# Will this change to a Trainium2 kernel pass its check?

The kernel runs 3 model parts in a row (beit, qwen317, starcoder3) on the 8 cores of one Trainium2 chip. It is written with Tile and Bass and kept as a source tree under src/, which a build step joins into one file. The check builds it, runs it in the instruction-level simulator with the race detector on, and compares the outputs with a reference. The source before the change passes.

## The change

~~~diff
--- a/src/beit/load.py
+++ b/src/beit/load.py
@@ -6,7 +6,7 @@
 X = (0, 1, 5, 6, 7)
 SEMS = ("b_pre", "b_ga", "b_own")
 OWN = 7 * 16
-MIXED = (("a_in", 80),)
+MIXED = (("a_sent", 80),)
 def first_loads(k):
     x, wq = k.ins["beit_x"], k.sb("b_wqkv")
     tiles = [(k.sb("b_x")[:, i, :], x[i * 128 : (i + 1) * 128, :], None) for i in range(TILES)]
--- a/src/common/mlp.py
+++ b/src/common/mlp.py
@@ -1,7 +1,7 @@
 from src.common import exchange, stream
 from src.common.kit import ACT, BF
 CHUNKS, CHUNK = 3, 256
-SEMS = ("m_o", "m_u", "m_s", "m_h", "m_t", "m_e", "m_d", "m_ed", "m_ea", "p_sent")
+SEMS = ("m_o", "m_u", "m_s", "m_h", "m_t", "m_e", "m_d", "m_ed", "m_ea", "p_sent", "p_sent0", "p_sent1")
 REMOTE = ("p_in0", "p_in1", "p_in2", "p_in3", "p_in4", "p_in5")
 ROWS = [("m_hid", (128, 2, 6, 128), BF), ("m_silu", (128, 2, CHUNK), BF)]
 FIRST_BANK = 2
@@ -66,8 +66,6 @@
     empty(k, k.nc.scalar, M, a, 1)
 def empty(k, engine, M, a, odd):
     s = k.sem
-    if M.sent:
-        engine.wait_ge(s["p_sent"], M.sent)
     for c in range(odd, M.chunks, 2):
         engine.wait_ge(s["m_d"], M.first + M.chunks * a + c + 1)
         out, ps = k.sb(M.part)[:, a, c * 512 : (c + 1) * 512], k.bank(4 + c % 4 if c else FIRST_BANK)
@@ -86,5 +84,5 @@
     nc, s, n = k.nc.gpsimd, k.sem, M.first + M.chunks * (a + 1)
     nc.wait_ge(s["m_ed"], n // 2)
     nc.wait_ge(s["m_ea"], n // 2)
-    exchange.scatter(k, k.sb(M.recv)[:, a, :], k.sb(M.part)[:, a, :], "R (S q) c -> S (R q) c", f"p_in{M.half + a}", "p_sent")
+    exchange.scatter(k, k.sb(M.recv)[:, a, :], k.sb(M.part)[:, a, :], "R (S q) c -> S (R q) c", f"p_in{M.half + a}", "p_sent" if M.half else f"p_sent{a}")
 
--- a/src/qwen/load.py
+++ b/src/qwen/load.py
@@ -17,10 +17,10 @@
     assert len(out) == BEIT_WDOWN - FILL
     return out
 def loads(k):
-    normed, handed, added, joined = (("h_in0", 16),), (("y_in0", 16),), (("o_in0", 16),), (("h2_in0", 16),)
-    out = [gate_up(k, 0, 1, MIXED), (k.sb("q_wo")[:], rows(k, "qwen317_w_o"), normed), gate_up(k, 1, 0, handed), gate_up(k, 1, 1, handed)]
+    normed, handed, mixed = (("h_sent", 32),), (("y_sent", 64),), (("o_sent0", 16),)
+    out = [gate_up(k, 0, 1, MIXED), (k.sb("q_wo")[:], rows(k, "qwen317_w_o"), MIXED), gate_up(k, 1, 0, normed), gate_up(k, 1, 1, handed)]
     down = rows(k, "qwen317_w_down")
-    out += [(k.sb("q_wdown")[:, m, :], down[:, m, :], (handed, handed, handed, added, added, joined)[m]) for m in range(6)]
+    out += [(k.sb("q_wdown")[:, m, :], down[:, m, :], handed if m < 3 else mixed) for m in range(6)]
     assert len(out) == END - BEIT_END
     return out
 def small_sp(k):
--- a/src/qwen/mlp.py
+++ b/src/qwen/mlp.py
@@ -7,7 +7,7 @@
 class M:
     arrived, gathered, input, tiles, order = "h2_in", "q_h2_all", "q_hx", FT, 0
     down, down_load, part, recv = "q_wdown", load.WDOWN, "q_part", "q_recv"
-    unit, half, first, chunks, blocks, sent = 0, 0, 0, 4, None, 32
+    unit, half, first, chunks, blocks = 0, 0, 0, 4, None
 def up_pe(k, u, at=None):
     nc, s, a, c = k.nc.tensor, k.sem, u // CHUNKS, u % CHUNKS
     if u == 0:
--- a/src/qwen/oproj.py
+++ b/src/qwen/oproj.py
@@ -4,7 +4,7 @@
 from src.common.kit import ACT, ADD, FREE, MUL
 from src.qwen import load
 from src.qwen.config import D, FT
-SEMS = ("x_o", "x_ed", "x_ea", "x_p", "x_d", "x_sq")
+SEMS = ("x_o", "x_ed", "x_ea", "x_p", "x_d", "x_sq", "o_sent0", "o_sent1")
 REMOTE = ("o_in0", "o_in1", "h2_in0", "h2_in1")
 def pe(k, a, c0=0, c1=4):
     nc, s = k.nc.tensor, k.sem
@@ -34,7 +34,7 @@
     nc, s = k.nc.gpsimd, k.sem
     nc.wait_ge(s["x_ed"], 2 * a + 2)
     nc.wait_ge(s["x_ea"], 2 * a + 2)
-    exchange.scatter(k, k.sb("q_recv_o")[:, a, :], k.sb("q_opart")[:, a, :], "R (S q) c -> S (R q) c", f"o_in{a}", "p_sent")
+    exchange.scatter(k, k.sb("q_recv_o")[:, a, :], k.sb("q_opart")[:, a, :], "R (S q) c -> S (R q) c", f"o_in{a}", f"o_sent{a}")
 def sums(k, a):
     return k.bank((0, 3)[a])
 def sum_pe(k, a):
--- a/src/sections/first.py
+++ b/src/sections/first.py
@@ -49,8 +49,6 @@
     q_attn.weights_pe(k, 1)
     q_attn.mix_pe(k, 1)
     q_oproj.pe(k, 1)
-    k.nc.tensor.wait_ge(k.sem["x_ea"], 4)
-    clock.spin(k, 7, 3)
 def act(k):
     b_load.gains(k, k.nc.scalar)
     consts.loads(k, k.nc.scalar, 0)
--- a/src/sections/fourth.py
+++ b/src/sections/fourth.py
@@ -3,7 +3,7 @@
 PIECES = (1, 2, 3)
 FIRST_USED = tuple(f"y2_sb{n}" for n in PIECES)
 USED = ("spread", "s_recv", "s_res", "s_y2", "ident")
-SENDS = {"a_sent": 5, "h_sent": 2, "d_sent": 5, "y_sent": 4, "p_sent": 8, "sent": 4}
+SENDS = {"a_sent": 5, "h_sent": 2, "d_sent": 5, "y_sent": 4, "o_sent0": 1, "o_sent1": 1, "p_sent0": 1, "p_sent1": 1, "p_sent": 4, "h3_sent0": 1, "sent": 3}
 def run(k):
     for n in PIECES:
         clock.spin(k, 2, 3)
--- a/src/star/load.py
+++ b/src/star/load.py
@@ -11,12 +11,12 @@
     out, up = [], rows(k, "starcoder3_w_up")
     for n in range(6):
         at = slice(n * GROUP, (n + 1) * GROUP)
-        out.append((k.sb("s_wup")[:, at, :], up[:, at, :], (("x_o", 8), ("p_sent", 32))))
+        out.append((k.sb("s_wup")[:, at, :], up[:, at, :], (("x_o", 8), ("o_sent0", 16), ("o_sent1", 16))))
     out.append((k.sb("s_bup")[0:1, :], k.ins["starcoder3_b_up"][:].unsqueeze(0), (("m_o", 8),)))
     bias = k.ins["starcoder3_b_down"][:].rearrange("(j c) -> j c", j=8)
     out.append((k.sb("s_bd")[:], bias.unsqueeze(0).to_broadcast([16, 8, 384]), None))
     down = rows(k, "starcoder3_w_down")
-    added, handed = (("p_in0", 16),), (("h3_in0", 16),)
+    added, handed = (("p_sent0", 16),), (("h3_sent0", 16),)
     windows = added, added, handed, handed, (("m_u", 6),), None
     for m in range(2 * CHUNKS):
         out.append((k.sb("s_wdown")[:, m, :], down[:, m, :], windows[m]))
--- a/src/star/mlp.py
+++ b/src/star/mlp.py
@@ -15,13 +15,14 @@
 class M:
     arrived, gathered, input, tiles, order = "h3_in", "s_h_all", "s_hx", FT, 8
     down, down_load, part, recv = "s_wdown", load.WDOWN, "s_part", "s_recv"
-    unit, half, first, chunks, blocks, sent = 6, 2, 8, 6, BLOCKS, 64
+    unit, half, first, chunks, blocks = 6, 2, 8, 6, BLOCKS
     before = 4
 def order_dve(k, a):
     nc, s = k.nc.vector, k.sem
     nc.wait_ge(s[f"{M.arrived}{a}"], exchange.LANDED)
     if a:
-        nc.wait_ge(s["p_sent"], M.sent)
+        for n in (0, 1):
+            nc.wait_ge(s[f"p_sent{n}"], exchange.SENT)
     for j in range(FT):
         out = k.sb(f"{M.input}{a}")[:, j, :].rearrange("p (r q) -> p r q", q=16)
         src = k.sb(f"{M.gathered}{a}")[:, :, j % WRAP * 16 : j % WRAP * 16 + 16]
--- a/src/star/norm.py
+++ b/src/star/norm.py
@@ -2,7 +2,7 @@
 from src.common.counts import ROOT_STAR, STAT_STAR
 from src.common.kit import ACT, ADD, FREE, MAX, MUL, SUB
 from src.star.config import WRAP
-SEMS = ("f_p", "f_d", "f_sq", "f_x", "f_rows")
+SEMS = ("f_p", "f_d", "f_sq", "f_x", "f_rows", "h3_sent0")
 REMOTE = ("h3_in0", "h3_in1", "y1_in")
 ROWS, RES = 256, 384
 def sum_pe(k, a):
@@ -79,5 +79,5 @@
     nc.tensor_tensor(rows.tiles(h), rows.tiles(t), rows.each_tile(rs, WRAP), MUL).then_inc(s["f_d"], 1)
 def norm_pool(k, a):
     k.nc.gpsimd.wait_ge(k.sem["f_d"], 7 * a + 7)
-    exchange.spread(k, k.sb(f"s_h_all{a}")[:], k.sb("s_h")[:, a, :], "R p c -> S p R c", f"h3_in{a}", "sent")
+    exchange.spread(k, k.sb(f"s_h_all{a}")[:], k.sb("s_h")[:, a, :], "R p c -> S p R c", f"h3_in{a}", "sent" if a else "h3_sent0")
 
~~~

## Review

The change replaces waits on landed data by waits on send semaphores, splits p_sent, and drops waits in src/common/mlp.py and src/sections/first.py. What do src/common/mlp.py and its waits look like?

~~~text
$ cat -n src/common/mlp.py | sed -n '1,80p'
1	from src.common import exchange, stream
2	from src.common.kit import ACT, BF
3	CHUNKS, CHUNK = 3, 256
4	SEMS = ("m_o", "m_u", "m_s", "m_h", "m_t", "m_e", "m_d", "m_ed", "m_ea", "p_sent")
5	REMOTE = ("p_in0", "p_in1", "p_in2", "p_in3", "p_in4", "p_in5")
6	ROWS = [("m_hid", (128, 2, 6, 128), BF), ("m_silu", (128, 2, CHUNK), BF)]
7	FIRST_BANK = 2
8	def order_dve(k, M, a):
9	    nc, s = k.nc.vector, k.sem
10	    nc.wait_ge(s[f"{M.arrived}{a}"], exchange.LANDED)
11	    if not a:
12	        nc.wait_ge(s["d_sent"], 5 * exchange.SENT)
13	    for g in range(M.tiles // 4):
14	        out = k.sb(f"{M.input}{a}")[:, 4 * g : 4 * g + 4, :].rearrange("p j (r q) -> p r j q", q=16)
15	        src = k.sb(f"{M.gathered}{a}")[:, :, 64 * g : 64 * g + 64].rearrange("p r (j q) -> p r j q", q=16)
16	        nc.tensor_copy(out, src).then_inc(s["m_o"], 1)
17	def ordered(k, M, a, j):
18	    if j % 4 == 0:
19	        k.nc.tensor.wait_ge(k.sem["m_o"], M.order + M.tiles // 4 * a + j // 4 + 1)
20	def turn_pe(k, M, u):
21	    nc, s, n, a = k.nc.tensor, k.sem, M.unit + u, u // CHUNKS
22	    nc.wait_ge(s["m_h"], n + 1)
23	    nc.wait_ge(s["m_e"], n)
24	    if u % CHUNKS == 0:
25	        nc.wait_ge(s["m_ed"], (M.first + M.chunks * a) // 2)
26	    for m in range(2):
27	        t = nc.transpose(k.bank_bf(4)[:, m * 128 : (m + 1) * 128], k.sb("m_tok")[:, n % 2, m * 128 : (m + 1) * 128], k.sb("ident")[:])
28	    t.then_inc(s["m_t"], 1)
29	def turn_dve(k, M, u):
30	    nc, s, n, a, c = k.nc.vector, k.sem, M.unit + u, u // CHUNKS, u % CHUNKS
31	    nc.wait_ge(s["m_t"], n + 1)
32	    if c == 0 and M.half:
33	        nc.wait_ge(s["m_d"], M.before * (a + 1))
34	    nc.tensor_copy(k.sb("m_hid")[:, a, 2 * c : 2 * c + 2, :], k.bank_bf(4)[:, 0:CHUNK].rearrange("p (m t) -> p m t", m=2)).then_inc(s["m_e"], 1)
35	def down_pe(k, M, a, after=None):
36	    nc, s, n = k.nc.tensor, k.sem, M.first + M.chunks * a
37	    def part(c, m0, m1):
38	        for m in range(m0, m1):
39	            if c == 0 and a == 0:
40	                stream.landed(k, nc, M.down_load + m)
41	            bank = FIRST_BANK if c == 0 else 4 + c % 4
42	            mm = nc.matmul(k.bank(bank), k.sb("m_hid")[:, a, m, :], columns(k.sb(M.down)[:, m, :], M, c), start=m == 0, stop=m == 5)
43	        if m1 == 6:
44	            mm.then_inc(s["m_d"], 1)
45	            if after and c in after:
46	                after[c]()
47	    if n:
48	        nc.wait_ge(s["m_ed"], n // 2)
49	        nc.wait_ge(s["m_ea"], n // 2)
50	    nc.wait_ge(s["m_e"], M.unit + CHUNKS * a + 2)
51	    for c in (0, 1):
52	        part(c, 0, 4)
53	    turn_pe(k, M, CHUNKS * a + 2)
54	    nc.wait_ge(s["m_e"], M.unit + CHUNKS * (a + 1))
55	    for c in (0, 1):
56	        part(c, 4, 6)
57	    for c in range(2, M.chunks):
58	        if c >= 4:
59	            nc.wait_ge(s["m_ea" if c % 2 else "m_ed"], (n + c - 4) // 2 + 1)
60	        part(c, 0, 6)
61	def columns(w, M, c):
62	    return w.rearrange("p (j c x) -> p c j x", j=M.blocks, x=512 // M.blocks)[:, c] if M.blocks else w[:, c * 512 : (c + 1) * 512]
63	def down_dve(k, M, a):
64	    empty(k, k.nc.vector, M, a, 0)
65	def down_act(k, M, a):
66	    empty(k, k.nc.scalar, M, a, 1)
67	def empty(k, engine, M, a, odd):
68	    s = k.sem
69	    if M.sent:
70	        engine.wait_ge(s["p_sent"], M.sent)
71	    for c in range(odd, M.chunks, 2):
72	        engine.wait_ge(s["m_d"], M.first + M.chunks * a + c + 1)
73	        out, ps = k.sb(M.part)[:, a, c * 512 : (c + 1) * 512], k.bank(4 + c % 4 if c else FIRST_BANK)
74	        if odd:
75	            engine.activation(out, ps, ACT.Copy).then_inc(s["m_ea"], 1)
76	        else:
77	            engine.tensor_copy(out, ps).then_inc(s["m_ed"], 1)
78	def down_pool_pieces(k, M, a, pieces):
79	    nc, s, n = k.nc.gpsimd, k.sem, M.first + M.chunks * a
80	    for lo, hi, landed in pieces:
~~~

Which files and lines under src/ place the tiles, such as q_wo, q_wdown, s_wup, s_wdown and the tiles they may overlay?

~~~text
$ grep -rnE 'q_wdown|q_wo\b|s_wup|s_wdown|q_part|q_opart|s_part|b_mixo' src
src/qwen/mlp.py:9:    down, down_load, part, recv = "q_wdown", load.WDOWN, "q_part", "q_recv"
src/qwen/plan.py:6:    weights, end = stack(W2, ("q_wqkv", (128, 16, 512), BF), ("q_wo", (128, 2, 2048), BF), ("q_wgu", (128, 16, 2, 768), BF), ("q_wdown", (128, 6, 2048), BF))
src/qwen/plan.py:13:    attn2, _ = stack(W1, ("q_opart", (128, 2, 2048), BF))
src/qwen/plan.py:22:    part, _ = stack(ACTS + 12_288, ("q_part", (128, 2, 2048), BF))
src/qwen/load.py:21:    out = [gate_up(k, 0, 1, MIXED), (k.sb("q_wo")[:], rows(k, "qwen317_w_o"), normed), gate_up(k, 1, 0, handed), gate_up(k, 1, 1, handed)]
src/qwen/load.py:23:    out += [(k.sb("q_wdown")[:, m, :], down[:, m, :], (handed, handed, handed, added, added, joined)[m]) for m in range(6)]
src/qwen/oproj.py:23:            mm = nc.matmul(k.bank(4 + c), k.sb("q_mixT")[:, a, g, :], k.sb("q_wo")[:, g, c * 512 : (c + 1) * 512], start=g == 0, stop=g == 1)
src/qwen/oproj.py:28:        k.nc.vector.tensor_copy(k.sb("q_opart")[:, a, c * 512 : (c + 1) * 512], k.bank(4 + c)).then_inc(k.sem["x_ed"], 1)
src/qwen/oproj.py:32:        k.nc.scalar.activation(k.sb("q_opart")[:, a, c * 512 : (c + 1) * 512], k.bank(4 + c), ACT.Copy).then_inc(k.sem["x_ea"], 1)
src/qwen/oproj.py:37:    exchange.scatter(k, k.sb("q_recv_o")[:, a, :], k.sb("q_opart")[:, a, :], "R (S q) c -> S (R q) c", f"o_in{a}", "p_sent")
src/sections/third.py:5:USED = ("spread", "ident", "ones", "m_hid", "m_tok", "s_hx1", "s_bup", "s_wup", "s_wdown", "s_part", "s_recv", "s_res", *FIRST_USED)
src/beit/attn.py:82:        exchange.scatter(k, k.sb("b_mixo")[a * 16 : (a + 1) * 16, :], k.sb("b_mix")[:, a, :], "R (S q) f -> S q (R f)", "a_in", "a_sent")
src/beit/plan.py:22:                      ("b_lsa", (80, 1024), BF), ("b_mixo", (80, 1024), BF), ("b_mixT", (128, 8, 80), BF), ("b_bv", (1, 128), BF),
src/beit/oproj.py:13:    nc, s, ident, mixo, h2 = k.nc.tensor, k.sem, k.sb("ident"), k.sb("b_mixo"), k.sb("b_h2")
src/star/mlp.py:17:    down, down_load, part, recv = "s_wdown", load.WDOWN, "s_part", "s_recv"
src/star/mlp.py:44:        mm = nc.matmul(ps, k.sb(f"s_hx{a}")[:, j, :], k.sb("s_wup")[:, j, c * CHUNK : (c + 1) * CHUNK], start=False, stop=j == FT - 1)
src/star/plan.py:6:    up, end = stack(W1, ("s_wup", (128, 24, 768), BF), ("s_bd", (128, 384), BF), ("s_res", (128, 2, 384), F32),
src/star/plan.py:9:    down, end = stack(W2, ("s_wdown", (128, 6, 3072), BF), ("s_y2", (128, 2, 384), BF))
src/star/plan.py:17:    part, end = stack(W2 + 61_440, ("s_part", (128, 2, 3072), BF))
src/star/load.py:14:        out.append((k.sb("s_wup")[:, at, :], up[:, at, :], (("x_o", 8), ("p_sent", 32))))
src/star/load.py:22:        out.append((k.sb("s_wdown")[:, m, :], down[:, m, :], windows[m]))
~~~

Lines 69 and 70 of src/common/mlp.py hold the wait that the change drops, and src/qwen/plan.py places q_wo and q_wdown at W2, q_opart at W1 and q_part at ACTS. At which offsets do these tiles lie?

~~~text
$ cat -n src/qwen/plan.py | sed -n '1,50p'
1	from src.common import mlp
2	from src.common.arena import stack
3	from src.common.kit import BF, F32
4	from src.common.layout import ACTS, TAIL, W1, W2
5	def plan():
6	    weights, end = stack(W2, ("q_wqkv", (128, 16, 512), BF), ("q_wo", (128, 2, 2048), BF), ("q_wgu", (128, 16, 2, 768), BF), ("q_wdown", (128, 6, 2048), BF))
7	    assert end == ACTS
8	    early, end = stack(TAIL, ("q_ss", (16, 2), F32), ("q_ss_all", (128, 2), F32), ("q_cs", (128, 2, 2, 64), BF), ("q_gn", (128, 2, 128), BF))
9	    attn, end = stack(W1, ("q_hT0", (128, 16, 128), BF), ("q_hT1", (128, 16, 128), BF), ("q_rope", (128, 2, 3, 2, 64), F32),
10	                      ("q_qk", (128, 2, 3, 128), BF), ("q_qkT", (128, 2, 3, 128), BF), ("q_junk", (128, 3, 128), BF), ("q_v", (128, 2, 128), BF), ("q_p", (128, 2, 2, 256), BF),
11	                      ("q_pT", (128, 2, 4, 128), BF), ("q_small", (128, 64), F32))
12	    assert end <= W1 + 27_136
13	    attn2, _ = stack(W1, ("q_opart", (128, 2, 2048), BF))
14	    attn3, end = stack(ACTS + 45_568, ("b_hg", (128, 2, 256), BF), ("q_mixT", (128, 2, 2, 128), BF))
15	    attn4, end = stack(ACTS + 49_152, ("q_tab", (128, 2, 2, 3, 2, 64), F32))
16	    rows, _ = stack(W2 + 73_728, ("vec_rows2", (128, 128), BF), ("q_gnrow", (1, 256), BF))
17	    wide = [row for name in ("q_h_all", "q_h2_all") for row in stack(ACTS, (f"{name}0", (128, 8, 256), BF))[0] + stack(ACTS + 33_792, (f"{name}1", (128, 8, 256), BF))[0]]
18	    recv, _ = stack(ACTS + 4_096, ("q_recv_o", (128, 2, 2048), BF))
19	    recv2, _ = stack(ACTS + 4_096, ("q_recv", (128, 2, 2048), BF))
20	    inputs = stack(ACTS + 20_480, ("q_hx0", (128, 16, 128), BF))[0] + stack(ACTS + 26_624, ("q_hx1", (128, 16, 128), BF))[0]
21	    tok, _ = stack(TAIL + 64, ("m_tok", (128, 2, 256), BF))
22	    part, _ = stack(ACTS + 12_288, ("q_part", (128, 2, 2048), BF))
23	    acts, end = stack(ACTS + 40_960, ("q_x1T", (128, 2, 256), F32), ("q_h2T", (128, 2, 256), BF), ("q_y1T", (128, 2, 384), BF), ("q_y1", (128, 2, 256), BF),
24	                      *mlp.ROWS, ("r_sq", (128, 2, 256), F32), ("r_g", (128, 2, 256), F32), ("r_tok", (128, 2, 64), F32), ("r_rs", (128, 2, 16), F32),
25	                      ("s_mom", (128, 2, 48), F32), ("s_h", (128, 2, 256), BF))
26	    assert end <= ACTS + 58_880, end - ACTS
27	    return weights + early + attn + attn2 + attn3 + attn4 + rows + recv + recv2 + wide + inputs + tok + part + acts
~~~

The BEiT plan holds b_mixo at line 22. Which BEiT tiles lie in the same bytes as the Qwen tiles?

~~~text
$ cat -n src/beit/plan.py | sed -n '1,60p'
1	from src.common.arena import stack
2	from src.common.kit import BF, F32
3	from src.common.layout import ACTS, TAIL, W1
4	def plan():
5	    weights, _ = stack(W1, ("b_toep", (128, 2, 1152), BF), ("b_wqkv", (128, 3, 8, 128), BF), ("b_wo", (128, 8, 1024), BF),
6	                       ("b_wup", (128, 8, 512), BF), ("b_wdown", (128, 4, 1024), BF))
7	    folded, _ = stack(W1 + 35_328, ("b_wf", (128, 3, 8, 128), BF), ("b_bvb", (128, 128), F32), ("b_vrow", (1, 128), F32), ("b_one", (1, 128), F32),
8	                      ("b_kb", (128, 1), F32))
9	    weights2, _ = stack(ACTS + 40_960, ("b_p", (128, 3, 640), BF))
10	    packs, _ = stack(ACTS + 55_296, ("vec_rows0", (128, 128), BF), ("vec_rows1", (128, 128), BF))
11	    first, _ = stack(ACTS, ("b_x", (128, 5, 1024), BF), ("b_hT", (128, 8, 640), BF))
12	    attn, end = stack(ACTS + 20_480, ("b_qT", (128, 2, 640), BF), ("b_kT", (128, 640), BF), ("b_v", (128, 5, 128), BF),
13	                      ("b_pT", (128, 2, 640), BF), ("b_mix", (128, 5, 128), BF), ("b_gb", (128, 2, 8), BF), ("b_g32", (128, 8), F32))
14	    assert end <= ACTS + 30_720
15	    ring, _ = stack(ACTS + 30_720, ("b_h", (128, 5, 1024), BF))
16	    mlp, end = stack(ACTS, ("b_h2T_all0", (128, 8, 8, 32), BF), ("b_h2T_all1", (128, 8, 8, 48), BF), ("b_recv", (128, 5, 1024), BF), ("b_part", (128, 5, 1024), BF),
17	                     ("b_hidT1", (128, 4, 384), BF), ("b_hidT0", (128, 4, 256), BF), ("b_h2", (80, 1024), BF), ("b_h2T0", (128, 8, 32), BF), ("b_h2T1", (128, 8, 48), BF),
18	                     ("b_ylate", (128, 3, 8, 16), F32))
19	    assert end <= ACTS + 40_960
20	    scaled = stack(ACTS + 55_296, ("b_h2s0", (128, 8, 32), F32))[0] + stack(ACTS + 56_832, ("b_h2s1", (128, 8, 48), F32))[0]
21	    keep, end = stack(ACTS + 40_960, ("b_x1", (80, 1024), F32), ("b_xb", (80, 1024), F32), ("b_bo", (80, 1024), BF),
22	                      ("b_lsa", (80, 1024), BF), ("b_mixo", (80, 1024), BF), ("b_mixT", (128, 8, 80), BF), ("b_bv", (1, 128), BF),
23	                      ("b_xown", (80, 1024), BF), ("b_bn", (128, 5, 2, 6), F32), ("b_mv", (128, 5, 2), F32), ("b_rs", (128, 5), F32),
24	                      ("b_nmax", (128, 10), F32), ("b_sum", (128, 10), F32), ("b_rec", (128, 10), F32), ("b_q8", (128, 1), F32),
25	                      ("b_bdl", (128, 8), F32), ("b_lsmT", (128, 8), F32), ("b_xbT", (128, 5, 8, 16), F32), ("b_y0T", (128, 5, 128), BF),
26	                      ("b_ytmp", (128, 2, 8, 16), F32), ("b_ysq", (128, 2, 128), BF), ("b_y0", (128, 5, 128), BF))
27	    assert end <= TAIL, end - ACTS
28	    return weights + weights2 + packs + folded + first + attn + ring + mlp + scaled + keep
~~~

The plans stack tiles over W1, W2, ACTS and TAIL; q_opart shares bytes with s_wup. The hazards are bytes under the rewritten load waits and the dropped p_sent wait, PSUM banks after the dropped x_ea wait, and the counts of the split semaphores. Where do the section files place mlp, oproj and norm work on the pool engine and the load batches on the sync engine?

~~~text
$ grep -rnE 'stream\.issue|loads\(|_pool\(|WDOWN|WUP|BUP|GATE_UP|WO\b' src
src/qwen/mlp.py:9:    down, down_load, part, recv = "q_wdown", load.WDOWN, "q_part", "q_recv"
src/qwen/mlp.py:14:        for n in load.GATE_UP:
src/qwen/load.py:1:from src.beit.load import END as BEIT_END, FILL, MIXED, WDOWN as BEIT_WDOWN, rows
src/qwen/load.py:5:WO = BEIT_END + 1
src/qwen/load.py:6:WDOWN = WO + 3
src/qwen/load.py:7:GATE_UP = (WKV + 2, BEIT_END, WO + 1, WO + 2)
src/qwen/load.py:8:END = WDOWN + 6
src/qwen/load.py:15:def first_loads(k):
src/qwen/load.py:17:    assert len(out) == BEIT_WDOWN - FILL
src/qwen/load.py:19:def loads(k):
src/qwen/load.py:38:def tables_pool(k):
src/qwen/oproj.py:12:        stream.landed(k, nc, load.WO)
src/qwen/oproj.py:33:def empty_pool(k, a):
src/qwen/oproj.py:69:def norm_pool(k, a):
src/sections/third.py:22:    s_mlp.rows_pool(k, 0)
src/sections/first.py:56:    consts.loads(k, k.nc.scalar, 0)
src/sections/first.py:57:    consts.loads(k, k.nc.scalar, 1, 0, 3)
src/sections/first.py:127:    b_fold.scale_pool(k)
src/sections/first.py:128:    b_oproj.residual_pool(k)
src/sections/first.py:131:    q_load.tables_pool(k)
src/sections/first.py:132:    b_mlp.down_pool(k, 0)
src/sections/first.py:133:    b_mlp.down_pool(k, 1)
src/sections/first.py:135:        b_tail.early_pool(k, a)
src/sections/first.py:136:        b_tail.square_pool(k, a)
src/sections/first.py:138:    b_mlp.down_pool(k, 2)
src/sections/first.py:139:    q_oproj.empty_pool(k, 0)
src/sections/first.py:141:    b_mlp.down_pool(k, 3)
src/sections/first.py:142:    q_oproj.norm_pool(k, 0)
src/sections/first.py:143:    b_mlp.down_pool(k, 4)
src/sections/first.py:144:    q_oproj.empty_pool(k, 1)
src/sections/first.py:146:    stream.issue(k, b_load.first_loads(k), 0)
src/sections/first.py:148:    stream.issue(k, q_load.first_loads(k), b_load.FILL)
src/sections/first.py:150:    consts.loads(k, k.nc.sync, 2)
src/sections/first.py:151:    stream.issue(k, b_load.down_load(k), b_load.WDOWN)
src/sections/first.py:152:    stream.issue(k, q_load.loads(k), b_load.END, b_load.END)
src/sections/fourth.py:14:        s_mlp.rows_pool(k, n)
src/sections/second.py:92:    q_oproj.norm_pool(k, 1)
src/sections/second.py:93:    b_tail.rows_pool(k)
src/sections/second.py:94:    mlp.down_pool(k, Q, 0)
src/sections/second.py:95:    s_norm.norm_pool(k, 0)
(76 lines in all)
~~~

The change removes a wait on x_ea and a spin at the end of the PE stream of src/sections/first.py. What do its DVE, pool and sync streams hold, and where do the loads start?

~~~text
$ cat -n src/sections/first.py | sed -n '80,159p'
80	    q_oproj.rows_act(k, 0)
81	    q_attn.soft_act(k, 1)
82	    b_mlp.down_act(k, 4)
83	    q_oproj.empty_act(k, 1)
84	def dve(k):
85	    consts.dve(k)
86	    b_ln1.zeros_dve(k)
87	    b_ln1.dve(k)
88	    b_attn.dve(k)
89	    consts.vecs_dve(k, 1)
90	    consts.dve_late(k)
91	    b_load.small_dve(k)
92	    b_oproj.dve(k)
93	    q_load.gains_dve(k)
94	    consts.vecs_dve(k, 2)
95	    b_mlp.down_dve(k, 0)
96	    b_mlp.down_dve(k, 1)
97	    for a in (0, 1):
98	        b_tail.reduce_dve(k, a)
99	        b_tail.gain_dve(k, a)
100	    b_mlp.down_dve(k, 2)
101	    q_qkv.order_dve(k, 0)
102	    q_qkv.root_dve(k, 0)
103	    q_qkv.rotate_dve(k, 0)
104	    q_qkv.order_dve(k, 1)
105	    q_qkv.heads_dve(k, 0)
106	    q_attn.turn_dve(k, 0)
107	    q_attn.soft_dve(k, 0)
108	    q_qkv.root_dve(k, 1)
109	    q_attn.norm_dve(k, 0)
110	    q_attn.weights_dve(k, 0)
111	    q_attn.mix_dve(k, 0)
112	    q_oproj.empty_dve(k, 0)
113	    q_qkv.rotate_dve(k, 1)
114	    b_mlp.down_dve(k, 3)
115	    q_qkv.heads_dve(k, 1)
116	    q_attn.turn_dve(k, 1)
117	    q_oproj.rows_dve(k, 0)
118	    q_attn.soft_dve(k, 1)
119	    q_oproj.norm_dve(k, 0)
120	    b_mlp.down_dve(k, 4)
121	    q_attn.norm_dve(k, 1)
122	    q_attn.weights_dve(k, 1)
123	    q_attn.mix_dve(k, 1)
124	    q_oproj.empty_dve(k, 1)
125	def pool(k):
126	    consts.pool(k)
127	    b_fold.scale_pool(k)
128	    b_oproj.residual_pool(k)
129	    b_attn.pool(k)
130	    b_oproj.pool(k)
131	    q_load.tables_pool(k)
132	    b_mlp.down_pool(k, 0)
133	    b_mlp.down_pool(k, 1)
134	    for a in (0, 1):
135	        b_tail.early_pool(k, a)
136	        b_tail.square_pool(k, a)
137	    k.nc.gpsimd.wait_ge(k.sem["y_in1"], 16)
138	    b_mlp.down_pool(k, 2)
139	    q_oproj.empty_pool(k, 0)
140	    k.nc.gpsimd.wait_ge(k.sem["o_in0"], 16)
141	    b_mlp.down_pool(k, 3)
142	    q_oproj.norm_pool(k, 0)
143	    b_mlp.down_pool(k, 4)
144	    q_oproj.empty_pool(k, 1)
145	def sp(k):
146	    stream.issue(k, b_load.first_loads(k), 0)
147	    b_load.own_sp(k, k.nc.sync.partition_id())
148	    stream.issue(k, q_load.first_loads(k), b_load.FILL)
149	    q_load.small_sp(k)
150	    consts.loads(k, k.nc.sync, 2)
151	    stream.issue(k, b_load.down_load(k), b_load.WDOWN)
152	    stream.issue(k, q_load.loads(k), b_load.END, b_load.END)
~~~

What does src/sections/second.py hold on PE, ACT and DVE after the dropped x_ea wait?

~~~text
$ cat -n src/sections/second.py | sed -n '1,80p'
1	from src.beit import tail as b_tail
2	from src.common import exchange, mlp, stream
3	from src.common.counts import TABLE
4	from src.qwen import mlp as q_mlp
5	from src.qwen import oproj as q_oproj
6	from src.star import load as s_load
7	from src.star import mlp as s_mlp
8	from src.star import norm as s_norm
9	Q, S = q_mlp.M, s_mlp.M
10	def pe(k):
11	    q_mlp.up_pe(k, 0)
12	    q_oproj.sum_pe(k, 1)
13	    b_tail.late_pe(k)
14	    q_mlp.up_pe(k, 1, {8: lambda: mlp.turn_pe(k, Q, 0), 12: lambda: q_oproj.square_pe(k, 1)})
15	    q_mlp.up_pe(k, 2, {4: lambda: b_tail.rows_pe(k), 8: lambda: mlp.turn_pe(k, Q, 1)})
16	    k.nc.tensor.wait_ge(k.sem["t_a"], 5)
17	    mlp.down_pe(k, Q, 0)
18	    q_mlp.up_pe(k, 3)
19	    q_mlp.up_pe(k, 4, {8: lambda: mlp.turn_pe(k, Q, 3)})
20	    q_mlp.up_pe(k, 5, {0: lambda: s_norm.sum_pe(k, 0), 8: lambda: mlp.turn_pe(k, Q, 4), 12: lambda: s_norm.total_pe(k, 0)})
21	    mlp.down_pe(k, Q, 1)
22	    s_mlp.up_pe(k, 0)
23	    s_norm.rows_pe(k, 0)
24	    s_mlp.up_pe(k, 1, {12: lambda: mlp.turn_pe(k, S, 0)})
25	    s_mlp.up_pe(k, 2, {8: lambda: mlp.turn_pe(k, S, 1), 12: lambda: s_norm.sum_pe(k, 1)})
26	    s_norm.total_pe(k, 1)
27	    mlp.down_pe(k, S, 0)
28	    s_norm.rows_pe(k, 1)
29	def act(k):
30	    k.warm("Silu", 3)
31	    q_mlp.up_act(k, 0)
32	    k.table(TABLE)
33	    q_oproj.rows_act(k, 1)
34	    k.warm("Silu", 6)
35	    q_mlp.up_act(k, 1)
36	    b_tail.rows_act(k)
37	    q_mlp.up_act(k, 2)
38	    mlp.down_act(k, Q, 0)
39	    q_mlp.up_act(k, 3)
40	    q_mlp.up_act(k, 4)
41	    s_norm.out_act(k, 0)
42	    k.table(TABLE)
43	    s_norm.root_act(k, 0)
44	    k.warm("Silu", 7)
45	    q_mlp.up_act(k, 5)
46	    mlp.down_act(k, Q, 1)
47	    k.warm("Gelu_apprx_tanh", 4)
48	    s_mlp.up_act(k, 0)
49	    s_norm.rows_act(k, 0)
50	    s_mlp.up_act(k, 1)
51	    s_norm.out_act(k, 1)
52	    k.table(TABLE)
53	    s_norm.root_act(k, 1)
54	    k.warm("Gelu_apprx_tanh", 5)
55	    s_mlp.up_act(k, 2)
56	    mlp.down_act(k, S, 0)
57	    s_norm.rows_act(k, 1)
58	def dve(k):
59	    mlp.order_dve(k, Q, 0)
60	    q_mlp.up_dve(k, 0)
61	    q_oproj.rows_dve(k, 1)
62	    mlp.turn_dve(k, Q, 0)
63	    b_tail.late_dve(k)
64	    q_oproj.norm_dve(k, 1)
65	    for u in (1, 2):
66	        q_mlp.up_dve(k, u)
67	        mlp.turn_dve(k, Q, u)
68	    mlp.down_dve(k, Q, 0)
69	    mlp.order_dve(k, Q, 1)
70	    q_mlp.up_dve(k, 3)
71	    mlp.turn_dve(k, Q, 3)
72	    q_mlp.up_dve(k, 4)
73	    s_norm.out_dve(k, 0)
74	    mlp.turn_dve(k, Q, 4)
75	    s_norm.moments_dve(k, 0)
76	    s_norm.norm_dve(k, 0)
77	    q_mlp.up_dve(k, 5)
78	    mlp.turn_dve(k, Q, 5)
79	    mlp.down_dve(k, Q, 1)
80	    s_mlp.order_dve(k, 0)
~~~

Which banks, waits and senders does src/qwen/oproj.py use in full?

~~~text
$ cat -n src/qwen/oproj.py | sed -n '1,75p'
1	from src.common import exchange, rows, stream
2	from src.common.consts import column
3	from src.common.counts import ROOT_QMLP, STAT_QMLP
4	from src.common.kit import ACT, ADD, FREE, MUL
5	from src.qwen import load
6	from src.qwen.config import D, FT
7	SEMS = ("x_o", "x_ed", "x_ea", "x_p", "x_d", "x_sq")
8	REMOTE = ("o_in0", "o_in1", "h2_in0", "h2_in1")
9	def pe(k, a, c0=0, c1=4):
10	    nc, s = k.nc.tensor, k.sem
11	    if a == 0 and c0 == 0:
12	        stream.landed(k, nc, load.WO)
13	    nc.wait_ge(s["q_me"], a + 1)
14	    if a:
15	        nc.wait_ge(s["x_ed"], 2)
16	        nc.wait_ge(s["x_ea"], 2)
17	    for c in range(c0, c1):
18	        if a == 0 and c < 2:
19	            nc.wait_ge(s["q_pe"], 1)
20	        if c >= 2:
21	            nc.wait_ge(s["d_ea" if c == 3 else "d_ed"], 3 + a)
22	        for g in range(2):
23	            mm = nc.matmul(k.bank(4 + c), k.sb("q_mixT")[:, a, g, :], k.sb("q_wo")[:, g, c * 512 : (c + 1) * 512], start=g == 0, stop=g == 1)
24	        mm.then_inc(s["x_o"], 1)
25	def empty_dve(k, a):
26	    for c in (0, 2):
27	        k.nc.vector.wait_ge(k.sem["x_o"], 4 * a + c + 1)
28	        k.nc.vector.tensor_copy(k.sb("q_opart")[:, a, c * 512 : (c + 1) * 512], k.bank(4 + c)).then_inc(k.sem["x_ed"], 1)
29	def empty_act(k, a):
30	    for c in (1, 3):
31	        k.nc.scalar.wait_ge(k.sem["x_o"], 4 * a + c + 1)
32	        k.nc.scalar.activation(k.sb("q_opart")[:, a, c * 512 : (c + 1) * 512], k.bank(4 + c), ACT.Copy).then_inc(k.sem["x_ea"], 1)
33	def empty_pool(k, a):
34	    nc, s = k.nc.gpsimd, k.sem
35	    nc.wait_ge(s["x_ed"], 2 * a + 2)
36	    nc.wait_ge(s["x_ea"], 2 * a + 2)
37	    exchange.scatter(k, k.sb("q_recv_o")[:, a, :], k.sb("q_opart")[:, a, :], "R (S q) c -> S (R q) c", f"o_in{a}", "p_sent")
38	def sums(k, a):
39	    return k.bank((0, 3)[a])
40	def sum_pe(k, a):
41	    nc, s = k.nc.tensor, k.sem
42	    nc.wait_ge(s[f"o_in{a}"], exchange.LANDED)
43	    nc.wait_ge(*((s["q_ex"], 4) if a else (s["q_v"], 1)))
44	    rows.add_up(k, sums(k, a), k.sb("q_recv_o")[:, a, :], FT).then_inc(s["x_p"], 1)
45	def square_pe(k, a):
46	    nc, s = k.nc.tensor, k.sem
47	    nc.wait_ge(s["stat"], STAT_QMLP + a + 1)
48	    nc.matmul(sums(k, a)[:, 256:272], k.sb("ones32")[:].to_broadcast([128, 128]), k.sb("r_tok")[:, a, 0:16], start=True, stop=True).then_inc(s["x_p"], 1)
49	def rows_dve(k, a):
50	    nc, s, x1 = k.nc.vector, k.sem, k.sb("q_x1T")[:, a, :]
51	    nc.wait_ge(s["x_p"], 2 * a + 1)
52	    y0 = k.sb("b_y0T")[:, a, :].unsqueeze(1).to_broadcast([128, 2, 128])
53	    nc.tensor_tensor(x1.rearrange("p (n c) -> p n c", n=2), sums(k, a)[:, 0:256].rearrange("p (n c) -> p n c", n=2), y0, ADD).then_inc(s["x_d"], 1)
54	    nc.wait_ge(s["x_d"], 3 * a + 1)
55	    gain = rows.each_token(column(k, "qwen317_g_m", 0, FT), FT)
56	    nc.tensor_tensor(rows.tiles(k.sb("r_g")[:, a, 0:256]), rows.tiles(x1), gain, MUL).then_inc(s["x_d"], 1)
57	    nc.wait_ge(s["x_sq"], a + 1)
58	    nc.tensor_reduce(k.sb("r_tok")[:, a, 0:16], k.sb("r_sq")[:, a, :].rearrange("p (q n) -> p q n", q=16), axis=FREE, op=ADD).then_inc(s["stat"], 1)
59	def rows_act(k, a):
60	    nc, s = k.nc.scalar, k.sem
61	    nc.wait_ge(s["x_d"], 3 * a + 1)
62	    nc.activation(k.sb("r_sq")[:, a, :].rearrange("p (q n) -> p n q", q=16), rows.tiles(k.sb("q_x1T")[:, a, :]), ACT.Square).then_inc(s["x_sq"], 1)
63	    nc.wait_ge(s["x_p"], 2 * a + 2)
64	    rows.inverse_root(k, k.sb("r_rs")[:, a, :], sums(k, a)[:, 256:272], ROOT_QMLP + a - 5, k.sb("eps6")[:], 1.0 / D)
65	def norm_dve(k, a):
66	    nc, s, rs = k.nc.vector, k.sem, k.sb("r_rs")[:, a, :]
67	    nc.wait_ge(s["root"], ROOT_QMLP + a + 1)
68	    nc.tensor_tensor(rows.tiles(k.sb("q_h2T")[:, a, :]), rows.tiles(k.sb("r_g")[:, a, 0:256]), rows.each_tile(rs, FT), MUL).then_inc(s["x_d"], 1)
69	def norm_pool(k, a):
70	    k.nc.gpsimd.wait_ge(k.sem["x_d"], 3 * a + 3)
71	    exchange.spread(k, k.sb(f"q_h2_all{a}")[:], k.sb("q_h2T")[:, a, :], "R p c -> S p R c", f"h2_in{a}", "sent")
~~~

The banks 4+c of q_oproj.pe are emptied under x_ed and x_ea. The Qwen up stage follows and likely uses PSUM banks that oproj used. Which banks and waits does src/qwen/mlp.py give it?

~~~text
$ cat -n src/qwen/mlp.py | sed -n '1,70p'
1	from src.common import stream
2	from src.common.counts import ROOT_QMLP
3	from src.common.kit import ACT, MUL
4	from src.common.mlp import CHUNK, CHUNKS, ordered
5	from src.qwen import load
6	from src.qwen.config import FT
7	class M:
8	    arrived, gathered, input, tiles, order = "h2_in", "q_h2_all", "q_hx", FT, 0
9	    down, down_load, part, recv = "q_wdown", load.WDOWN, "q_part", "q_recv"
10	    unit, half, first, chunks, blocks, sent = 0, 0, 0, 4, None, 32
11	def up_pe(k, u, at=None):
12	    nc, s, a, c = k.nc.tensor, k.sem, u // CHUNKS, u % CHUNKS
13	    if u == 0:
14	        for n in load.GATE_UP:
15	            stream.landed(k, nc, n)
16	        nc.wait_ge(s["root"], ROOT_QMLP + 1)
17	    if u >= 2:
18	        nc.wait_ge(s["m_h"], u - 1)
19	    for j in range(FT):
20	        ordered(k, M, a, j)
21	        if at and j in at:
22	            at[j]()
23	        mm = nc.matmul(k.bank(u % 2), k.sb(f"q_hx{a}")[:, j, :], k.sb("q_wgu")[:, j, :, c * CHUNK : (c + 1) * CHUNK], start=j == 0, stop=j == FT - 1)
24	    mm.then_inc(s["m_u"], 1)
25	def up_act(k, u):
26	    nc, s = k.nc.scalar, k.sem
27	    nc.wait_ge(s["m_u"], u + 1)
28	    if u >= 2:
29	        nc.wait_ge(s["m_h"], u - 1)
30	    nc.activation(k.sb("m_silu")[:, u % 2, :], k.bank(u % 2)[:, 0:CHUNK], ACT.Silu).then_inc(s["m_s"], 1)
31	def up_dve(k, u):
32	    nc, s = k.nc.vector, k.sem
33	    nc.wait_ge(s["m_s"], u + 1)
34	    if u >= 2:
35	        nc.wait_ge(s["m_t"], u - 1)
36	    nc.tensor_tensor(k.sb("m_tok")[:, u % 2, :], k.bank(u % 2)[:, CHUNK : 2 * CHUNK], k.sb("m_silu")[:, u % 2, :], MUL).then_inc(s["m_h"], 1)
~~~

up_pe of src/qwen/mlp.py uses banks 0 and 1 and waits m_o, which DVE sets after empty_dve(1); unit 2 waits m_h 1. late_pe comes before any m_h wait. Which banks and waits does src/beit/tail.py use?

~~~text
$ cat -n src/beit/tail.py | sed -n '1,80p'
1	from src.beit.config import EARLY, FT, ORDER, TILES
2	from src.common import exchange, rows
3	from src.common.consts import column
4	from src.common.kit import ACT, ADD, MUL
5	SEMS = ("t_p", "t_d", "t_a", "t_g", "y_sent")
6	REMOTE = ("y_in0", "y_in1", "ss_in0", "ss_in1", "y0_in")
7	def reduce_pe(k, a):
8	    nc, s = k.nc.tensor, k.sem
9	    nc.wait_ge(s[f"d_in{a}"], exchange.LANDED)
10	    nc.wait_ge(s["d_ea" if a else "d_ed"], 1)
11	    rows.add_up(k, k.bank(4 + a), k.sb("b_recv")[:, a, :], FT).then_inc(s["t_p"], 1)
12	def late_pe(k):
13	    nc, s = k.nc.tensor, k.sem
14	    nc.wait_ge(s["d_in2"], (TILES - EARLY) * exchange.LANDED)
15	    nc.wait_ge(s["x_ed"], 4)
16	    for a in range(EARLY, TILES):
17	        mm = rows.add_up(k, k.bank(6)[:, (a - EARLY) * 128 : (a - EARLY + 1) * 128], k.sb("b_recv")[:, a, :], FT)
18	    mm.then_inc(s["t_p"], 1)
19	def late_dve(k):
20	    nc, s, n = k.nc.vector, k.sem, TILES - EARLY
21	    nc.wait_ge(s["t_p"], 5)
22	    scale = k.sb("b_lsmT")[:].unsqueeze(1).unsqueeze(3).to_broadcast([128, n, FT, 16])
23	    nc.tensor_tensor(k.sb("b_ylate")[:], k.bank(6)[:, 0 : n * 128].rearrange("p (a j q) -> p a j q", a=n, q=16), scale, MUL).then_inc(s["t_d"], 1)
24	    nc.wait_ge(s["t_d"], 5)
25	    out = k.sb("b_y0T")[:, EARLY:TILES, :].rearrange("p a (j q) -> p a j q", q=16)
26	    nc.tensor_tensor(out, k.sb("b_ylate")[:], k.sb("b_xbT")[:, EARLY:TILES, :, :], ADD).then_inc(s["t_d"], 1)
27	def reduce_dve(k, a):
28	    nc, s, tmp = k.nc.vector, k.sem, k.sb("b_ytmp")[:, a, :, :]
29	    nc.wait_ge(s["t_p"], 2 * a + 1)
30	    scale = k.sb("b_lsmT")[:].unsqueeze(2).to_broadcast([128, FT, 16])
31	    nc.tensor_tensor(tmp, k.bank(4 + a)[:, 0:128].rearrange("p (j q) -> p j q", q=16), scale, MUL).then_inc(s["t_d"], 1)
32	    nc.wait_ge(s["t_d"], 2 * a + 1)
33	    nc.tensor_tensor(k.sb("b_y0T")[:, a, :], tmp.rearrange("p j q -> p (j q)"), k.sb("b_xbT")[:, a, :, :].rearrange("p j q -> p (j q)"), ADD).then_inc(s["t_d"], 1)
34	def square_act(k, a):
35	    nc, s = k.nc.scalar, k.sem
36	    nc.wait_ge(s["t_d"], 2 * a + 2)
37	    nc.activation(k.sb("b_ysq")[:, a, :], k.sb("b_y0T")[:, a, :], ACT.Square).then_inc(s["t_a"], 1)
38	def square_pe(k, a):
39	    nc, s = k.nc.tensor, k.sem
40	    nc.wait_ge(s["t_a"], 2 * a + 1)
41	    for j in range(FT):
42	        mm = nc.matmul(k.bank(4 + a)[0:16, 0:1], k.sb("b_ysq")[:, a, j * 16 : (j + 1) * 16], k.sb("ones")[:, 0:1], start=j == 0, stop=j == FT - 1)
43	    mm.then_inc(s["t_p"], 1)
44	def square_out(k, a):
45	    nc, s = k.nc.scalar, k.sem
46	    nc.wait_ge(s["t_p"], 2 * a + 2)
47	    nc.activation(k.sb("q_ss")[:, a : a + 1], k.bank(4 + a)[0:16, 0:1], ACT.Copy).then_inc(s["t_a"], 1)
48	def gain_dve(k, a):
49	    nc, s = k.nc.vector, k.sem
50	    nc.wait_ge(s["t_d"], 2 * a + 2)
51	    out = k.sb("b_hg")[:, a, :].rearrange("p (n c) -> p n c", n=2)
52	    for n in range(2):
53	        op = nc.tensor_tensor(rows.tiles(out[:, n, :]), rows.tiles(k.sb("b_y0T")[:, a, :]), rows.each_token(column(k, "qwen317_g_a", 8 * n, 8), 8), MUL)
54	    op.then_inc(s["t_g"], 1)
55	def early_pool(k, a):
56	    k.nc.gpsimd.wait_ge(k.sem["t_g"], a + 1)
57	    exchange.spread(k, k.sb(f"q_h_all{a}")[:], k.sb("b_hg")[:, a, :], "R p t -> S p R t", f"y_in{a}", "y_sent")
58	def square_pool(k, a):
59	    k.nc.gpsimd.wait_ge(k.sem["t_a"], 2 * a + 2)
60	    exchange.spread(k, k.sb("q_ss_all")[:, a : a + 1], k.sb("q_ss")[:, a : a + 1], "R q c -> S (R q) c", f"ss_in{a}", "y_sent")
61	def rows_pe(k):
62	    nc, s = k.nc.tensor, k.sem
63	    nc.wait_ge(s["t_d"], 6)
64	    nc.wait_ge(s["x_ea"], 4)
65	    for a in range(TILES):
66	        t = nc.transpose(k.bank_bf(7)[:, a * 128 : (a + 1) * 128], k.sb("b_y0T")[:, a, :], k.sb("ident")[:])
67	    t.then_inc(s["t_p"], 1)
68	def rows_act(k):
69	    nc, s = k.nc.scalar, k.sem
70	    nc.wait_ge(s["t_p"], 6)
71	    nc.activation(k.sb("b_y0")[:].rearrange("p a c -> p (a c)"), k.bank_bf(7)[:, 0 : TILES * 128], ACT.Copy).then_inc(s["t_a"], 1)
72	def rows_pool(k):
73	    def place(a):
74	        tile = k.y0_all[ORDER[a] * 128 : ORDER[a] * 128 + 128, :]
75	        return lambda rank: tile[16 * rank : 16 * rank + 16, :].rearrange("q (j f) -> j q f", j=FT)
76	    k.nc.gpsimd.wait_ge(k.sem["t_a"], 5)
77	    exchange.to_first(k, [(place(a), k.sb("b_y0")[:, a, :]) for a in range(TILES)], "y0_in")
~~~

late_pe waits x_ed 4 and rows_pe waits x_ea 4. up_pe in src/qwen/mlp.py writes banks 0 and 1, and sum_pe(1) writes bank 3. Which banks does src/qwen/attn.py use?

~~~text
$ cat -n src/qwen/attn.py | sed -n '5,84p'
5	MX, SUM = 20, 28
6	def turn_pe(k, a):
7	    nc, s = k.nc.tensor, k.sem
8	    nc.wait_ge(s["q_rot"], 6 * a + 6)
9	    if a:
10	        nc.wait_ge(s["q_td"], 1)
11	    for h in range(3):
12	        t = nc.transpose(k.bank_bf(2)[:, h * 128 : (h + 1) * 128], k.sb("q_qk")[:, a, h, :], k.sb("ident")[:])
13	    t.then_inc(s["q_t"], 1)
14	def scores_pe(k, a):
15	    nc, s, qkT = k.nc.tensor, k.sem, k.sb("q_qkT")
16	    nc.wait_ge(s["q_td"], 2 * a + 1)
17	    nc.wait_ge(*((s["q_ex"], 2) if a else (s["u_g"], 8)))
18	    for g in range(2):
19	        ps = k.bank(3)[:, g * 256 : g * 256 + 128 * (a + 1)]
20	        if a:
21	            nc.matmul(ps[:, 0:128], qkT[:, a, g, :], qkT[:, 0, 2, :], start=True, stop=True)
22	        diag = ps[:, a * 128 : (a + 1) * 128]
23	        nc.matmul(diag, k.sb("ident")[:], k.sb("mask")[:], start=True, stop=False)
24	        mm = nc.matmul(diag, qkT[:, a, g, :], qkT[:, a, 2, :], start=False, stop=True)
25	    mm.then_inc(s["q_s"], 1)
26	def weights_pe(k, a):
27	    nc, s = k.nc.tensor, k.sem
28	    nc.wait_ge(s["q_nd"], 3 * a + 3)
29	    if a:
30	        nc.wait_ge(s["d_ed"], 5)
31	    for g in range(2):
32	        for c in range(a + 1):
33	            at = (g * (a + 1) + c) * 128
34	            t = nc.transpose(k.bank_bf(4)[:, at : at + 128], k.sb("q_p")[:, a, g, c * 128 : (c + 1) * 128], k.sb("ident")[:])
35	    t.then_inc(s["q_pt"], 1)
36	def mix_pe(k, a):
37	    nc, s = k.nc.tensor, k.sem
38	    nc.wait_ge(s["q_pe"], a + 1)
39	    nc.wait_ge(s["q_v"], a + 1)
40	    if a:
41	        nc.wait_ge(s["d_ea"], 5)
42	    for g in range(2):
43	        for c in range(a + 1):
44	            mm = nc.matmul(k.bank(5)[:, g * 128 : (g + 1) * 128], k.sb("q_v")[:, c, :], k.sb("q_pT")[:, a, g * (a + 1) + c, :], start=c == 0, stop=c == a)
45	    mm.then_inc(s["q_mm"], 1)
46	def turn_dve(k, a):
47	    nc, s = k.nc.vector, k.sem
48	    nc.wait_ge(s["q_t"], a + 1)
49	    nc.tensor_copy(k.sb("q_qkT")[:, a, :, :], k.bank_bf(2)[:, 0:384].rearrange("p (h t) -> p h t", h=3)).then_inc(s["q_td"], 1)
50	    small = k.sb("q_small")
51	    nc.tensor_scalar(small[:, FS + 2 * a : FS + 2 * a + 2], small[:, FR + 4 * a : FR + 4 * a + 2], SCALE, 0.0, MUL, ADD).then_inc(s["q_td"], 1)
52	def soft_dve(k, a):
53	    nc, s, small = k.nc.vector, k.sem, k.sb("q_small")
54	    mx = small[:, MX + 2 * a : MX + 2 * a + 2]
55	    nc.wait_ge(s["q_s"], a + 1)
56	    nc.tensor_reduce(mx, k.bank(3)[:, 0:512].rearrange("p (g r) -> p g r", g=2)[:, :, 0 : 128 * (a + 1)], axis=FREE, op=MAX, negate=True).then_inc(s["q_sd"], 1)
57	    nc.wait_ge(s["q_sd"], 2 * a + 1)
58	    nc.wait_ge(s["q_td"], 2 * a + 2)
59	    nc.tensor_tensor(mx, mx, small[:, FS + 2 * a : FS + 2 * a + 2], MUL).then_inc(s["q_sd"], 1)
60	def soft_act(k, a):
61	    nc, s, small = k.nc.scalar, k.sem, k.sb("q_small")
62	    nc.wait_ge(s["q_sd"], 2 * a + 2)
63	    for g in range(2):
64	        n = 2 * a + g
65	        nc.activation(k.sb("q_p")[:, a, g, 0 : 128 * (a + 1)], k.bank(3)[:, g * 256 : g * 256 + 128 * (a + 1)], ACT.Exp, bias=small[:, MX + n : MX + n + 1],
66	                      scale=small[:, FS + n : FS + n + 1], accum_out=small[:, SUM + n : SUM + n + 1]).then_inc(s["q_ex"], 1)
67	def norm_dve(k, a):
68	    nc, s, small = k.nc.vector, k.sem, k.sb("q_small")
69	    tot = small[:, SUM + 2 * a : SUM + 2 * a + 2]
70	    nc.wait_ge(s["q_ex"], 2 * a + 2)
71	    nc.reciprocal(tot, tot).then_inc(s["q_nd"], 1)
72	    nc.wait_ge(s["q_nd"], 3 * a + 1)
73	    for g in range(2):
74	        p = k.sb("q_p")[:, a, g, 0 : 128 * (a + 1)]
75	        nc.tensor_scalar(p, p, tot[:, g : g + 1], 0.0, MUL, ADD).then_inc(s["q_nd"], 1)
76	def weights_dve(k, a):
77	    nc, s, n = k.nc.vector, k.sem, 2 * (a + 1)
78	    nc.wait_ge(s["q_pt"], a + 1)
79	    nc.tensor_copy(k.sb("q_pT")[:, a, 0:n, :], k.bank_bf(4)[:, 0 : n * 128].rearrange("p (n t) -> p n t", n=n)).then_inc(s["q_pe"], 1)
80	def mix_dve(k, a):
81	    nc, s = k.nc.vector, k.sem
82	    nc.wait_ge(s["q_mm"], a + 1)
83	    nc.tensor_copy(k.sb("q_mixT")[:, a, :, :], k.bank(5)[:, 0:256].rearrange("p (g t) -> p g t", g=2)).then_inc(s["q_me"], 1)
~~~

rows_pe waits x_ea 4 before bank 7 and before down_pe(Q, 0) uses banks 5 and 7, and late_pe waits x_ed 4 for bank 6. Banks 0 and 1 stay open. Who reads bank 1 in src/qwen/qkv.py, and who waits on that?

~~~text
$ cat -n src/qwen/qkv.py | sed -n '7,80p'
7	RS, SSU, FR, FS, R2 = 0, 2, 8, 16, 24
8	def order_dve(k, a):
9	    nc = k.nc.vector
10	    nc.wait_ge(k.sem[f"y_in{a}"], exchange.LANDED)
11	    for g in range(4):
12	        out = k.sb(f"q_hT{a}")[:, 4 * g : 4 * g + 4, :].rearrange("p j (r q) -> p r j q", q=16)
13	        src = k.sb(f"q_h_all{a}")[:, :, 64 * g : 64 * g + 64].rearrange("p r (j q) -> p r j q", q=16)
14	        nc.tensor_copy(out, src).then_inc(k.sem["q_gd"], 1)
15	def pe(k, a, j0, j1):
16	    nc, s = k.nc.tensor, k.sem
17	    for j in range(j0, j1):
18	        if a == 0 and j == 0:
19	            for n in (load.WQ, load.WKV, load.WKV + 1):
20	                stream.landed(k, nc, n)
21	        if j % 4 == 0:
22	            nc.wait_ge(s["q_gd"], 4 * a + j // 4 + 1)
23	        mm = nc.matmul(k.bank(a), k.sb(f"q_hT{a}")[:, j, :], k.sb("q_wqkv")[:, j, :], start=j == 0, stop=j == FT - 1)
24	    if j1 == FT:
25	        mm.then_inc(s["q_qkv"], 1)
26	def root_act(k, a):
27	    nc, s, small = k.nc.scalar, k.sem, k.sb("q_small")
28	    nc.wait_ge(s[f"ss_in{a}"], exchange.LANDED)
29	    rows.inverse_root(k, small[:, RS + a : RS + a + 1], k.sb("q_ss_all")[:, a : a + 1], ROOT_QIN[a] - 5, k.sb("eps6")[:], 1.0 / 1024)
30	def root_dve(k, a):
31	    nc, s, small = k.nc.vector, k.sem, k.sb("q_small")
32	    rs, r2 = (small[:, at + a : at + a + 1] for at in (RS, R2))
33	    nc.wait_ge(s["root"], ROOT_QIN[a] + 1)
34	    nc.scalar_tensor_tensor(r2, rs, 1.0 / DH, rs, MUL, MUL).then_inc(s["q_r2"], 1)
35	def rotate_dve(k, a):
36	    nc, s, rope, tab, qk = k.nc.vector, k.sem, k.sb("q_rope"), k.sb("q_tab"), k.sb("q_qk")
37	    nc.wait_ge(s["q_qkv"], a + 1)
38	    nc.wait_ge(*((s["q_rot"], 6) if a else (s["q_tab"], 8)))
39	    for t in range(2):
40	        nc.tensor_tensor(rope[:, t].rearrange("p h two c -> p (h two c)"), k.bank(a)[:, 0 : 3 * DH], tab[:, a, t].rearrange("p h two c -> p (h two c)"), MUL).then_inc(s["q_rot"], 1)
41	    nc.wait_ge(s["q_rot"], 6 * a + 2)
42	    for n, op in enumerate((SUB, ADD)):
43	        nc.tensor_tensor(qk[:, a, :, n * 64 : n * 64 + 64], rope[:, 0, :, n, :], rope[:, 1, :, 1 - n, :], op).then_inc(s["q_rot"], 1)
44	def heads_act(k, a):
45	    nc, s, small = k.nc.scalar, k.sem, k.sb("q_small")
46	    nc.wait_ge(s["q_rot"], 6 * a + 2)
47	    for h in range(3):
48	        nc.activation(k.sb("q_junk")[:, h, :], k.bank(a)[:, h * DH : (h + 1) * DH], ACT.Square,
49	                      accum_out=small[:, SSU + 3 * a + h : SSU + 3 * a + h + 1]).then_inc(s["q_sq"], 1)
50	    nc.wait_ge(s["q_r2"], a + 1)
51	    nc.wait_ge(s["q_sq"], 3 * a + 3)
52	    rows.inverse_root(k, small[:, FR + 4 * a : FR + 4 * a + 3], small[:, SSU + 3 * a : SSU + 3 * a + 3], ROOT_QK[a] - 5, k.sb("eps6")[:], small[:, R2 + a : R2 + a + 1])
53	    nc.activation(k.sb("q_v")[:, a, :], k.bank(a)[:, 3 * DH : 4 * DH], ACT.Copy, scale=small[:, RS + a : RS + a + 1]).then_inc(s["q_v"], 1)
54	def heads_dve(k, a):
55	    nc, s, small, qk = k.nc.vector, k.sem, k.sb("q_small"), k.sb("q_qk")
56	    fr = small[:, FR + 4 * a : FR + 4 * a + 3]
57	    nc.wait_ge(s["root"], ROOT_QK[a] + 1)
58	    nc.tensor_scalar(fr, fr, small[:, RS + a : RS + a + 1], 0.0, MUL, ADD).then_inc(s["q_rot"], 1)
59	    nc.wait_ge(s["q_rot"], 6 * a + 5)
60	    nc.tensor_scalar(qk[:, a, 2, :], qk[:, a, 2, :], fr[:, 2:3], 0.0, MUL, ADD).then_inc(s["q_rot"], 1)
~~~

src/qwen/qkv.py closes bank 1: mix_pe(1) waits q_v 2, and q_v comes after the bank 1 reads on ACT. Does the check pass?

## Verdict

1. The change gates loads by local sends, splits p_sent, drops the p_sent wait in empty() and the final x_ea wait and spin on PE.
2. PSUM: up_pe needs m_o, set on DVE after empty_dve(1). Bank 1 was last read on ACT before q_v 2, which mix_pe(1) waits for. late_pe waits x_ed 4 before bank 6. rows_pe waits x_ea 4 before bank 7 and before down_pe(Q, 0) takes banks 5 and 7. The banks are closed.
3. q_part (ACTS+12288 to 20480) does not touch q_opart at W1. It covers b_recv from ACTS+12288 on, which reduce_pe(1) and late_pe read on PE ahead of the m_d that empty() waits for.
4. s_wup covers q_opart: both o_sent and x_o 8 are waited for.
5. Every split send semaphore has one sender; SENDS counts sent 3 and likely p_sent 4.
6. Likely passes.

Forecast: passes.

## The check

~~~text
tile_stack_beit_qwen317_starcoder3.py: 37 modules, 1785 lines
Relative error of output 0 in the simulator: 3.366e-03
Relative error of output 1 in the simulator: 4.792e-03
Relative error of output 2 in the simulator: 5.425e-03
1 passed
~~~

## What the pass rests on

The changed kernel passed. The s_wup loads start at W1 and cover q_opart, whose second half lies at W1+4096 to W1+8192. Does the o_sent1 wait in src/star/load.py line 14 alone keep the loads off the second send?

The s_wup load for n=0 fills W1 to W1+6144, and n=1 the next 6144 bytes, while q_opart half 1 lies at W1+4096 to W1+8192. x_o 8 shows that the matmuls ended, not that the copies of DVE and ACT into that half did: ACT's copy of chunk 3 waits for x_o 8 itself, and the scatter that reads the half waits for x_ea 4, so both come later. o_sent1 is what holds the loads back until that send has read its bytes. Without it the sync queue should start the load unordered with those copies and the send.

~~~diff
--- a/src/star/load.py
+++ b/src/star/load.py
@@ -11,7 +11,7 @@
     out, up = [], rows(k, "starcoder3_w_up")
     for n in range(6):
         at = slice(n * GROUP, (n + 1) * GROUP)
-        out.append((k.sb("s_wup")[:, at, :], up[:, at, :], (("x_o", 8), ("o_sent0", 16), ("o_sent1", 16))))
+        out.append((k.sb("s_wup")[:, at, :], up[:, at, :], (("x_o", 8), ("o_sent0", 16))))
     out.append((k.sb("s_bup")[0:1, :], k.ins["starcoder3_b_up"][:].unsqueeze(0), (("m_o", 8),)))
     bias = k.ins["starcoder3_b_down"][:].rearrange("(j c) -> j c", j=8)
     out.append((k.sb("s_bd")[:], bias.unsqueeze(0).to_broadcast([16, 8, 384]), None))
~~~

Data race: the race detector likely raises RaceCondition between the sync queue's s_wup write at W1 and the access to q_opart half 1 by DVE, ACT or the scatter.

~~~text
tile_stack_beit_qwen317_starcoder3.py: 37 modules, 1785 lines
E   concourse.bass_interp.WorkerRaceCondition: Worker process crashed during simulation: 1 (exit code 1), 2 (exit code 1), 3 (exit code 1), 4 (exit code 1), 6 (exit code 1), 8 (exit code 1)
E   Worker 1 raised bass_rust.RaceCondition: Single-core race (core 0)
E   WRITE(timed_kernel/s_wup_214) without proper synchronization with prior op READ(timed_kernel/q_opart_186) that updates o_sent1 to 16, but this WRITE only waited on o_sent1 >= 0. The prior op reads the source of core 0's remote-DMA group 18: 1 of 8 directions arrived; core 0 semaphore 226: arrival value 2, this WRITE is ordered after 0 (semaphore values counted in increments since the start of the program). The current op is SDMA packets on HWDGE queue of SP (qSPDynamicHW) engines 0,1,2,3,4,5,6,7,8,9,10,11,12,13,14,15 (#44 on engine 0).
E   Prior Instruction I-2793 :  PL RemoteDMABroadcastHostgenTriggerAnt wait:S[x_ea]>=4 out=[dt.bfloat16@timed_kernel/q_recv_o_192_set+2048:[[4096, 128], [1, 2048]]] in=[dt.bfloat16@timed_kernel/q_opart_186_set+2048:[[4096, 128], [1, 2048]]] contiguous_bytes=4096 remote_sem=226 remote_sem_name=o_in1 local_sem_update=SyncUpdate(sync_type='semaphore', id=192, ant_name='o_sent1', update_mode='sem-add-imm', update_value=16, update_reg=None) src_stride_d=4194304 src_stride_i=262144 src_stride_j=0 dst_stride_s=4194304 dst_stride_i=262144 dst_stride_j=0 dim_i=16 dim_j=1 dst_shared=False cce=0 cce_dtype=0 replica_group_size=8 port_peer_only=False  layer=timed_kernel
E   Current Instruction I-318 :  SP DMACopy wait:S[o_sent0]>=16 out=[dt.bfloat16@timed_kernel/s_wup_214_set:[[18432, 128], [768, 4], [1, 768]]] in=[dt.bfloat16@starcoder3_w_up_set:[[768, 128], [98304, 4], [1, 768]]] queue=qSPDynamicHW mode=Copy oob_is_err=True cce_op=AluOpType.bypass single_packet=False ant_dge_precooked=True  update:S[ring4]+=16 layer=timed_kernel
E   Prior READ AP: PhysicalAccessPattern(ap=[[4096, 16], [1, 2048]], offset=2048, dtype=dt.bfloat16, dynamic_ap_info=None, memref='timed_kernel/q_opart_186', memsetref='timed_kernel/q_opart_186_set', shape_register=None, bass_ap=None)
E   Current WRITE AP: PhysicalAccessPattern(ap=[[18432, 128], [768, 4], [1, 768]], offset=0, dtype=dt.bfloat16, dynamic_ap_info=None, memref='timed_kernel/s_wup_214', memsetref='timed_kernel/s_wup_214_set', shape_register=None, bass_ap=None)
E   Shadow view of prior READ:1252
E   Shadow view of current WRITE:1262
E   Prior Instruction Traceback:
E     File "test_sim_stack_beit_qwen317_starcoder3.py", line 1161, in test_tile_stack_beit_qwen317_starcoder3
E       _rtest()
E     File "test_sim_stack_beit_qwen317_starcoder3.py", line 867, in test_tile_stack_beit_qwen317_starcoder3
E       _ret = tile_stack_beit_qwen317_starcoder3_kernel(tc, ins, outs)
E     File "src/main.py:62, in tile_stack_beit_qwen317_starcoder3_kernel
E       sections_first__pool(k)
E     File "src/sections/first.py:142, in sections_first__pool
E       qwen_oproj__empty_pool(k, 1)
E     File "src/qwen/oproj.py:37, in qwen_oproj__empty_pool
E       common_exchange__scatter(k, k.sb("q_recv_o")[:, a, :], k.sb("q_opart")[:, a, :], "R (S q) c -> S (R q) c", f"o_in{a}", f"o_sent{a}")
E     File "src/common/exchange.py:9, in common_exchange__scatter
E       k.nc.gpsimd.remote_dma_broadcast_einops(out, src, k.sem[landed], k.sem[sent], rearrange=pattern, sizes=sizes or None)
E     File "concourse/bass.py", line 830, in remote_dma_broadcast_einops
E   Current Instruction Traceback:
E     File "test_sim_stack_beit_qwen317_starcoder3.py", line 1161, in test_tile_stack_beit_qwen317_starcoder3
E       _rtest()
E     File "test_sim_stack_beit_qwen317_starcoder3.py", line 867, in test_tile_stack_beit_qwen317_starcoder3
E       _ret = tile_stack_beit_qwen317_starcoder3_kernel(tc, ins, outs)
E     File "src/main.py:55, in tile_stack_beit_qwen317_starcoder3_kernel
E       sections_second__sp(k)
E     File "src/sections/second.py:105, in sections_second__sp
E       common_stream__issue(k, star_load__loads(k), star_load__WUP, star_load__WUP)
E     File "src/common/stream.py:13, in common_stream__issue
E       sp.dma_start(out=out, in_=src, max_dma_last_dim=common_stream__RUN if long else None).then_inc(k.sem[f"ring{n % common_sems__RING}"], 16)
E   caused by RuntimeError: in instruction I-318: OpDebugInfo(OpDebugInfoData { op_name: None, tensorizer_id: None, filename: Some("tile_stack_beit_qwen317_starcoder3.py"), lineno: Some(200), bass_funcname: Some("common_stream__issue"), kernel_name: Some("test_tile_stack_beit_qwen317_starcoder3:timed_kernel"), 
E   (The other workers' errors are in this exception's `raised`, and on stderr.)
1 failed
~~~

## Why

In src/star/load.py the s_wup loads, placed at W1 over q_opart, now wait for x_o 8, o_sent0 16 and o_sent1 16 instead of x_o 8 and p_sent 32. src/qwen/oproj.py gives each half's scatter its own o_sent semaphore, so the overwrite still follows both sends. The changed kernel passed; with o_sent1 16 taken away, the race detector raised RaceCondition between the s_wup write on the SP queue and the scatter's read of q_opart half 1. The runs do not isolate the other edits, such as the x_ea wait dropped on PE.

In these runs, the loads over q_opart held when they waited for x_o 8 and the sends of both halves, and raced when they waited for x_o 8 and the first half's send alone.

Read before the verdict: src/common/mlp.py:1-80, src/qwen/plan.py:1-50, src/beit/plan.py:1-60, src/sections/first.py:80-159, src/sections/second.py:1-80, src/qwen/oproj.py:1-75, src/qwen/mlp.py:1-70, src/beit/tail.py:1-80, src/qwen/attn.py:5-84, src/qwen/qkv.py:7-80.
